# Will this change to a Trainium2 kernel pass its check?

The kernel runs 3 model parts in a row (fastc, vitl, phimoe) on the 8 cores of one Trainium2 chip. It is written with Tile and Bass and kept as a source tree under src/, which a build step joins into one file. The check builds it, runs it in the instruction-level simulator with the race detector on, and compares the outputs with a reference. The source before the change passes.

## The change

~~~diff
--- a/src/fastc/conv.py
+++ b/src/fastc/conv.py
@@ -92,7 +92,7 @@
         stay_warm(m, 7)
         done.pe = [f.mix_got, m.const.ident, m.const.pick, f.rows, f.pw1, f.diag, f.pw2, *m.arena.pairs[0:3]]
         done.act = [f.late.cols]
-        done.dve = [f.x, *s.own(), *s.xn, f.late.cols, f.mask]
+        done.dve = [f.x, *s.own(), f.late.cols, f.mask]
         done.pool = [s.rstd, s.mv, m.const.half]
         done.at(zero, f.u)
 
--- a/src/fastc/ffn.py
+++ b/src/fastc/ffn.py
@@ -44,6 +44,8 @@
             made = pe.did(last)
             if g in now:
                 join(m, f, done, x, g, made, tail)
+            if g == 0:
+                meanwhile.between()
         meanwhile.end()
         done.pe += [*up, *down, f.rows, m.const.ident, m.const.pick, f.hid, m.arena.pairs[2]]
         done.act += [columns.cols, f.hid]
--- a/src/fastc/start.py
+++ b/src/fastc/start.py
@@ -90,8 +90,10 @@
         for j in range(2):
             for g in range(2):
                 self.trig = act.did(nc.scalar.copy(out=f.trig[:, j, g, :, :], in_=f.angles[:, j, g, :].unsqueeze(1).to_broadcast([80, 4, 32])))
+    def between(self):
+        m, f = self.m, self.f
         for c, w in enumerate((f.wq, f.wk)):
-            act.did(nc.scalar.copy(out=f.wqk[:, :, :, c, :], in_=w[:, :, :].rearrange("p k (h c) -> p k h c", c=64)))
+            self.wqk = m.dve.did(m.nc.vector.tensor_copy(out=f.wqk[:, :, :, c, :], in_=w[:, :, :].rearrange("p k (h c) -> p k h c", c=64)))
     def end(self):
         m, f, nc, pe, act = self.m, self.f, self.m.nc, self.m.pe, self.m.act
         act.wait(f.late.turn(m, 0, line=act))
@@ -104,10 +106,10 @@
                 last = nc.tensor.transpose(ps[:, g * 80 : g * 80 + 80], f.trig[:, j, g, :, :].rearrange("p c n -> p (c n)"), m.const.ident[0:80, 0:80])
         act.wait(pe.did(last))
         act.did(nc.scalar.copy(out=f.trigT[:, :, :].rearrange("p j t -> p (j t)"), in_=m.arena.bank16(1)[:, 0 : 2 * OWN]))
-        pe.wait(act.now())
     def last(self, done):
         f, m = self.f, self.m
         done.pe += [f.early.rows, f.taps.rows, f.late.rows, f.trig]
-        done.act += [f.trig, f.angles, f.wqk, f.wq, f.wk, f.late.cols, f.trigT, m.arena.pairs[0]]
+        done.at(self.wqk, f.wqk, f.wq, f.wk)
+        done.act += [f.trig, f.angles, f.late.cols, f.trigT, m.arena.pairs[0]]
         done.at(self.made, f.diag, f.taps.cols, m.const.ident, m.const.minus, f.rot, f.qT, f.kT, f.V)
 
--- a/src/schedule.py
+++ b/src/schedule.py
@@ -38,7 +38,7 @@
     with opened(m, [c[:, :, :, :] for c in v.c_all], 2) as cc:
         conv(m, f)
         stream.start(10, 11)
-        ffn(m, f, f.x, "f2", f.f2up, f.f2down, Fold(m, v), then_out(m, f), 9, now=(0,))
+        ffn(m, f, f.x, "f2", f.f2up, f.f2down, Fold(m, v), then_out(m, f), 5, now=(0,))
         turn_out(m, f, 0)
         cc.send(to_next(f, v, 0))
         second_group(m, f)
--- a/src/vitl/fold.py
+++ b/src/vitl/fold.py
@@ -20,6 +20,8 @@
         dve.wait(zero)
         dve.did(nc.vector.memset(v.kT[64:65, :, :], 1.0))
         dve.did(nc.vector.memset(v.V[:, :, :, 64:65], 1.0))
+    def between(self):
+        pass
     def end(self):
         pass
     def last(self, done):
~~~

## Review

The diff alters release lists in conv.py and start.py, moves two copies from the scalar to the vector engine, drops a wait, and changes one number in schedule.py. What order do the lines of src/fastc/ffn.py give to the calls on meanwhile, the per-group loop, and the release lists, and what does the ninth argument set?

~~~text
$ cat -n src/fastc/ffn.py | sed -n '1,61p'
1	from src.common.consts import add_row
2	from src.common.engines import Banks, section
3	from src.common.names import ACT, ALU
4	from src.common.norms import Turner, in_turn
5	from src.common.warm import keep_warm
6	from src.fastc.config import GROUPS, HIDDEN, ROWS
7	def add_bias(m, out, rows, r, n):
8	    return m.nc.tensor.matmul(out, lhsT=rows[:, :], rhs=m.const.ident[:, r : r + 1].to_broadcast([128, n]), start=False, stop=True)
9	def up_tiles(m, f, up, tag, hT, banks):
10	    nc, pe, act, ticks = m.nc, m.pe, m.act, []
11	    for t in range(16):
12	        b, w, c = banks.take(), up[t * len(up) // 16], t * 128 % (HIDDEN // len(up))
13	        ps = m.arena.bank(b)[:, 0 : GROUPS * ROWS].rearrange("p (g t) -> p g t", g=GROUPS)
14	        for i, k in enumerate(in_turn(4)):
15	            pe.wait(hT[0][k], hT[1][k])
16	            last = nc.tensor.matmul(ps, lhsT=w[:, k, c : c + 128], rhs=f.hT[:, :, k, :], start=i == 0, stop=i == 3)
17	        act.wait(pe.did(last))
18	        ticks.append(act.did(nc.scalar.activation(out=f.hid[:, :, t, :], in_=ps, func=ACT.Silu, bias=f.cols(f"b_{tag}up", t))))
19	        banks.give(b, ticks[t])
20	    return ticks
21	def ffn(m, f, x, tag, up, down, meanwhile, tail, warm, now=(0, 1)):
22	    nc, pe, act, s = m.nc, m.pe, m.act, f.norm
23	    rows, columns = 16 // len(down), f.early if tag == "f1" else f.late
24	    row, at = f.row("b_" + tag + "down")
25	    with section(m, "ffn_" + tag) as done:
26	        meanwhile.before()
27	        turner, hT = Turner(m, done, f.hT, ROWS), []
28	        for g in range(GROUPS):
29	            turner.flip(lambda k: s.xn[g][:, 128 * k : 128 * k + 128], 4)
30	            done.at(pe.now(), s.xn[g])
31	            keep_warm(m, 3 if g else warm, 3)
32	            hT.append(turner.scaled(f.hT[:, g, :, :], 4, lambda k: f.cols("g_" + tag, k), lambda k: f.cols("b_" + tag, k), alone=g == 0))
33	        meanwhile.emit()
34	        hid = up_tiles(m, f, up, tag, hT, Banks(m, (0, 1, 2, 3)))
35	        meanwhile.later(hid[1])
36	        done.at(pe.now(), f.hT, m.arena.pairs[0], m.arena.pairs[1])
37	        done.at(act.now(), m.arena.pairs[0], m.arena.pairs[1])
38	        for g in range(GROUPS):
39	            ps = m.arena.bank(4 + g)[0:ROWS, :]
40	            add_row(m, ps, row, at, ROWS)
41	            for k in range(16):
42	                pe.wait(hid[k])
43	                last = nc.tensor.matmul(ps, lhsT=f.hid[:, g, k, :], rhs=down[k // rows][:, k % rows, :], start=False, stop=k == 15)
44	            made = pe.did(last)
45	            if g in now:
46	                join(m, f, done, x, g, made, tail)
47	        meanwhile.end()
48	        done.pe += [*up, *down, f.rows, m.const.ident, m.const.pick, f.hid, m.arena.pairs[2]]
49	        done.act += [columns.cols, f.hid]
50	        done.dve += [f.x, *s.own(), columns.cols]
51	        done.pool += [s.rstd, s.mv, m.const.half]
52	        meanwhile.last(done)
53	def join(m, f, done, x, g, made, tail):
54	    m.dve.wait(made)
55	    t = m.dve.did(m.nc.vector.scalar_tensor_tensor(f.x[:, g, :], m.arena.bank(4 + g)[0:ROWS, :], 0.5, x[:, g, :], ALU.mult, ALU.add))
56	    done.at(t, m.arena.pairs[2], x.tensor if hasattr(x, "tensor") else x)
57	    tail(done, g, t)
58	def then_norm(m, f, eps):
59	    def tail(done, g, tick):
60	        done.at(f.norm.norm(m, g, f.x[:, g, :], eps, tick), f.norm.xn[g])
61	    return tail
~~~

In ffn.py the ninth argument goes to keep_warm. Which calls surround the changed ffn call in src/schedule.py, and what order of phases do these lines set?

~~~text
$ cat -n src/schedule.py | sed -n '1,80p'
1	from src.common.exchange import aside, in_written_order, opened
2	from src.common.names import BF16
3	from src.common.stream import Stream, hold
4	from src.fastc import attend as fc_attend
5	from src.fastc.conv import conv
6	from src.fastc.config import EPS
7	from src.fastc.ffn import ffn, then_norm
8	from src.fastc.final import second_group, then_out, to_next, to_rows, turn_out
9	from src.fastc.qkv import queries_keys, to_heads, values, values_to_heads
10	from src.fastc.start import Meanwhile, load_small, start
11	from src.fastc.state import Fastc
12	from src.phimoe import attend as ph_attend
13	from src.phimoe.leave import leave, mix_to_all, y2_to_all
14	from src.phimoe.prepare import prepare
15	from src.phimoe.qkv import last_rows
16	from src.phimoe.qkv import to_rows as y1_to_rows
17	from src.phimoe.state import Phimoe
18	from src.vitl import attend as vl_attend
19	from src.vitl.enter import enter
20	from src.vitl.fold import Fold, fold_bias_now
21	from src.vitl.mlp import mlp, project
22	from src.vitl.state import Vitl
23	def fastc(m, f, v, h, stream):
24	    start(m, f, stream)
25	    ffn(m, f, f.xin, "f1", f.f1up, f.f1down, Meanwhile(m, f), then_norm(m, f, EPS), 3)
26	    with opened(m, [f.qT[0:64, :], f.kT[0:64, :]], 2) as cc:
27	        queries_keys(m, f)
28	        cc.send(*to_heads(f))
29	    with opened(m, [f.V[:, :, 0:64]], 3, "values") as cc:
30	        values(m, f)
31	        cc.send(*values_to_heads(f))
32	    stream.start(4, 5, 6, behind=(f.kT, f.V))
33	    with opened(m, [f.mix_got[0:84, :, :]], 1) as cc:
34	        fc_attend.attend(m, f)
35	        cc.send(fc_attend.to_owners(f))
36	    load_small(m, f, v, h)
37	    stream.start(7, 8, 9, behind=(f.mix_got,))
38	    with opened(m, [c[:, :, :, :] for c in v.c_all], 2) as cc:
39	        conv(m, f)
40	        stream.start(10, 11)
41	        ffn(m, f, f.x, "f2", f.f2up, f.f2down, Fold(m, v), then_out(m, f), 9, now=(0,))
42	        turn_out(m, f, 0)
43	        cc.send(to_next(f, v, 0))
44	        second_group(m, f)
45	        fold_bias_now(m, v)
46	        turn_out(m, f, 1)
47	        cc.send(to_next(f, v, 1))
48	def vitl(m, f, v, h, stream, y0_all):
49	    enter(m, v)
50	    stream.start(12, 13, behind=v.c_all)
51	    aside(m, (), *to_rows(f, y0_all))
52	    stream.start(14)
53	    v.load_late(m, y0_all)
54	    with opened(m, [v.mix_got[:, :, :]], 1) as cc:
55	        vl_attend.attend(m, v)
56	        cc.send(vl_attend.to_owners(v))
57	    m.nc.sync.dma_start(out=m.outs[0][:, :], in_=y0_all[:, :])
58	    project(m, v)
59	    with opened(m, [h.c_all[:, :, :]], 1) as cc:
60	        stream.start(15, behind=(v.mix_got,))
61	        mlp(m, v, h)
62	        cc.send(last_rows(h))
63	    stream.start(16, 17)
64	def phimoe(m, v, h):
65	    prepare(m, h)
66	    aside(m, (h.c_all,), y1_to_rows(v, h))
67	    with opened(m, [h.mix_all[:, :, :]], 1) as cc:
68	        ph_attend.attend(m, h)
69	        cc.send(mix_to_all(h))
70	    hold(m, (h.mix_all,))
71	    m.nc.sync.dma_start(out=m.outs[1][:, :].rearrange("(r p) f -> p r f", p=128), in_=h.y1_all[:, :, :])
72	    with opened(m, [h.y2_all[h.norm.p, :]], 1) as cc:
73	        leave(m, h)
74	        cc.send(y2_to_all(h))
75	    m.nc.sync.dma_start(out=m.outs[2][:, :], in_=h.y2_all[h.norm.p, :])
76	def run(m):
77	    y0_all = m.nc.dram_tensor("y0_all", [1280, 512], BF16)
78	    stream = Stream(m)
79	    f, v, h = Fastc(m, stream), Vitl(m, stream), Phimoe(m, stream)
80	    with in_written_order(m):
~~~

ffn.py takes section from src/common/engines.py. How do did, now, wait and at work, and which semaphores do they count on?

~~~text
$ cat -n src/common/engines.py | sed -n '1,51p'
1	from contextlib import contextmanager
2	class Line:
3	    def __init__(self, sem, engine):
4	        self.engine, self.sem, self.n, self.seen = engine, sem, 0, {}
5	    def did(self, ins):
6	        ins.then_inc(self.sem, 1)
7	        self.n += 1
8	        return self, self.n
9	    def wait(self, *ticks):
10	        for tick in ticks:
11	            if tick is None:
12	                continue
13	            line, n = tick
14	            if self.seen.get(line, 0) < n:
15	                self.engine.wait_ge(line.sem, n)
16	                self.seen[line] = n
17	    def now(self):
18	        return self, self.n
19	class Done:
20	    def __init__(self):
21	        self.pe, self.act, self.dve, self.pool, self.more = [], [], [], [], {}
22	    def at(self, tick, *tensors):
23	        line, n = tick
24	        self.more.setdefault((line.sem, n), []).extend(tensors)
25	@contextmanager
26	def section(m, name):
27	    lines = {"pe": m.pe, "act": m.act, "dve": m.dve, "pool": m.pool}
28	    for line in lines.values():
29	        line.n, line.seen = 0, {}
30	    done, table = Done(), {}
31	    with m.tc.tile_critical(name=name, done=table):
32	        yield done
33	        for key, line in lines.items():
34	            tensors = getattr(done, key)
35	            assert line.n > 0 or not tensors, (name, key)
36	            if line.n:
37	                table.setdefault((line.sem, line.n), []).extend(whole(t) for t in tensors)
38	        for key, tensors in done.more.items():
39	            table.setdefault(key, []).extend(whole(t) for t in tensors)
40	def whole(t):
41	    return t[(slice(None),) * len(t.shape)]
42	class Banks:
43	    def __init__(self, m, banks):
44	        self.m, self.banks, self.turn, self.free = m, banks, 0, {}
45	    def take(self):
46	        b = self.banks[self.turn % len(self.banks)]
47	        self.turn += 1
48	        self.m.pe.wait(self.free.get(b))
49	        return b
50	    def give(self, b, tick):
51	        self.free[b] = tick
~~~

ffn.py, schedule.py and engines.py showed that section restarts every Line count and that the ninth ffn argument goes to keep_warm. They did not show the rest of Meanwhile in start.py. What do its later, end and last methods order?

~~~text
$ cat -n src/fastc/start.py | sed -n '75,112p'
75	    def emit(self):
76	        m, f, nc, dve = self.m, self.f, self.m.nc, self.m.dve
77	        for k in range(4):
78	            for j in range(TAPS):
79	                dve.did(nc.vector.tensor_scalar(f.diag[:, k, j, :], m.const.ident[:, :], f.taps("taps", 4 * j + k), None, ALU.mult))
80	        zero = [dve.did(nc.vector.memset(t, 0.0)) for t in (f.rot[:, :], f.qT[:, :], f.kT[:, :])][-1]
81	        dve.wait(zero)
82	        dve.did(nc.vector.memset(f.kT[64:65, :], 1.0))
83	        dve.did(nc.vector.memset(f.V[:, :, 64:65], 1.0))
84	        for a in (0, 64):
85	            dve.did(nc.vector.tensor_copy(out=f.rot[a : a + 32, a + 32 : a + 64], in_=m.const.ident[a : a + 32, a : a + 32]))
86	            dve.did(nc.vector.tensor_copy(out=f.rot[a + 32 : a + 64, a : a + 32], in_=m.const.minus[a + 32 : a + 64, a + 32 : a + 64]))
87	        self.made = dve.now()
88	    def later(self, tick):
89	        m, f, nc, act = self.m, self.f, self.m.nc, self.m.act
90	        for j in range(2):
91	            for g in range(2):
92	                self.trig = act.did(nc.scalar.copy(out=f.trig[:, j, g, :, :], in_=f.angles[:, j, g, :].unsqueeze(1).to_broadcast([80, 4, 32])))
93	        for c, w in enumerate((f.wq, f.wk)):
94	            act.did(nc.scalar.copy(out=f.wqk[:, :, :, c, :], in_=w[:, :, :].rearrange("p k (h c) -> p k h c", c=64)))
95	    def end(self):
96	        m, f, nc, pe, act = self.m, self.f, self.m.nc, self.m.pe, self.m.act
97	        act.wait(f.late.turn(m, 0, line=act))
98	        c = f.late.at["b_pw1"] + 4
99	        act.did(nc.scalar.mul(f.late.cols[:, c : c + 4], f.late.cols[:, c : c + 4], 0.5))
100	        pe.wait(self.trig)
101	        for j in range(2):
102	            ps = m.arena.bank16(1)[:, j * OWN : (j + 1) * OWN]
103	            for g in range(2):
104	                last = nc.tensor.transpose(ps[:, g * 80 : g * 80 + 80], f.trig[:, j, g, :, :].rearrange("p c n -> p (c n)"), m.const.ident[0:80, 0:80])
105	        act.wait(pe.did(last))
106	        act.did(nc.scalar.copy(out=f.trigT[:, :, :].rearrange("p j t -> p (j t)"), in_=m.arena.bank16(1)[:, 0 : 2 * OWN]))
107	        pe.wait(act.now())
108	    def last(self, done):
109	        f, m = self.f, self.m
110	        done.pe += [f.early.rows, f.taps.rows, f.late.rows, f.trig]
111	        done.act += [f.trig, f.angles, f.wqk, f.wq, f.wk, f.late.cols, f.trigT, m.arena.pairs[0]]
112	        done.at(self.made, f.diag, f.taps.cols, m.const.ident, m.const.minus, f.rot, f.qT, f.kT, f.V)
~~~

Those lines showed end finishing with a PE wait on the scalar count, later holding the copies of wq and wk, and last releasing wqk on the scalar count. What writes and reads s.xn in conv.py, and where else in that section are its tiles released?

~~~text
$ cat -n src/fastc/conv.py | sed -n '1,80p'
1	from src.common.consts import add_row
2	from src.common.engines import Banks, section
3	from src.common.names import ACT, ALU
4	from src.common.norms import Turner, in_turn
5	from src.common.warm import keep_warm, stay_warm
6	from src.fastc.config import EPS, GROUPS, HALO, ROWS, TAPS, WINDOW
7	def project(m, f, done, key, w, hT, order):
8	    nc, pe, dve, made = m.nc, m.pe, m.dve, []
9	    for g in range(GROUPS):
10	        add_row(m, m.arena.bank(4 + g)[0:ROWS, :], *f.row(key), ROWS)
11	    for g in range(GROUPS):
12	        ps, ticks = m.arena.bank(4 + g)[0:ROWS, :], hT(g)
13	        for n, k in enumerate(order):
14	            pe.wait(ticks[k])
15	            last = nc.tensor.matmul(ps, lhsT=f.hT[:, g, k, :], rhs=w[:, k, :], start=False, stop=n == 3)
16	        made.append(pe.did(last))
17	    def add(g):
18	        dve.wait(made[g])
19	        t = dve.did(nc.vector.tensor_tensor(f.x[:, g, :], m.arena.bank(4 + g)[0:ROWS, :], f.x[:, g, :], ALU.add))
20	        if key == "b_pw2":
21	            done.at(t, m.arena.pairs[2])
22	        return f.x[:, g, :], t
23	    out = f.norm.norm_both(m, [lambda: add(0), lambda: add(1)], EPS)
24	    for g in range(GROUPS if key == "b_pw2" else 0):
25	        done.at(out[g], f.norm.xn[g])
26	    return out
27	def gated(m, f, hT):
28	    nc, pe, act, dve = m.nc, m.pe, m.act, m.dve
29	    gates, values, (rows, at) = Banks(m, (0, 1)), Banks(m, (2, 3)), f.row("b_pw1")
30	    for t in range(4):
31	        b = [gates.take(), values.take()]
32	        ps = [m.arena.bank(i)[:, 0:WINDOW] for i in b]
33	        nc.tensor.matmul(ps[1], lhsT=rows[:, t * 128 : t * 128 + 128], rhs=m.const.pick[:, at, 0:WINDOW], start=True, stop=False)
34	        for j, c in ((0, 512 + t * 128), (1, t * 128)):
35	            out = ps[j].rearrange("p (g t) -> p g t", g=GROUPS)
36	            for n, k in enumerate(in_turn(4)):
37	                pe.wait(hT[0][k], hT[1][k])
38	                last = nc.tensor.matmul(out, lhsT=f.pw1[:, k, c : c + 128], rhs=f.hT[:, :, k, :], start=j == 0 and n == 0, stop=n == 3)
39	            ready = pe.did(last)
40	            if j == 0:
41	                act.wait(ready)
42	                gate = act.did(nc.scalar.activation(out=f.gate[:, t, :], in_=ps[0], func=ACT.Tanh, scale=0.5, bias=f.gate_bias(t)))
43	                gates.give(b[0], gate)
44	        dve.wait(ready, gate)
45	        made = dve.did(nc.vector.scalar_tensor_tensor(f.u[:, t, HALO : HALO + WINDOW], f.gate[:, t, :], 1.0, ps[1], ALU.add, ALU.mult))
46	        values.give(b[1], made)
47	    dve.wait(made)
48	    for side, c in ((0, HALO), (1, WINDOW)):
49	        made = dve.did(nc.vector.tensor_scalar(f.u[:, :, c : c + HALO], f.u[:, :, c : c + HALO], f.mask[:, side : side + 1], None, ALU.mult))
50	    return made
51	def conv(m, f):
52	    nc, pe, act, dve, pool, s = m.nc, m.pe, m.act, m.dve, m.pool, f.norm
53	    xn_block = lambda g: lambda k: s.xn[g][:, 128 * k : 128 * k + 128]
54	    with section(m, "conv") as done:
55	        turner = Turner(m, done, f.hT, ROWS)
56	        for c in (slice(0, HALO), slice(HALO + WINDOW, 224)):
57	            zero = pool.did(nc.gpsimd.memset(f.u[:, :, c], 0.0))
58	        def turned_mix(g):
59	            turner.flip(lambda k: f.mix_got[:, g, 128 * k : 128 * k + 128], 4)
60	            return turner.plain(f.hT[:, g, :, :], 4)
61	        xn = project(m, f, done, "b_o", f.wo, turned_mix, in_turn(4))
62	        done.at(pe.now(), f.wo)
63	        keep_warm(m, 7)
64	        hT = []
65	        for g in range(GROUPS):
66	            turner.flip(xn_block(g), 4, xn[g])
67	            keep_warm(m, 3 if g else 6)
68	            hT.append(turner.scaled(f.hT[:, g, :, :], 4, lambda k: f.cols("g_c", k), lambda k: f.cols("b_c", k), alone=g == 0))
69	        made = gates = gated(m, f, hT)
70	        done.at(act.now(), f.gate, m.arena.pairs[0])
71	        keep_warm(m, 2, 5)
72	        pe.wait(made, zero)
73	        conved = []
74	        for g in range(GROUPS):
75	            for t in range(4):
76	                ps = m.arena.bank(4 + g)[:, t * 128 : t * 128 + 128]
77	                for j in range(TAPS):
78	                    c = g * ROWS + j
79	                    last = nc.tensor.matmul(ps, lhsT=f.u[:, t, c : c + 128], rhs=f.diag[:, t, j, :], start=j == 0, stop=j == TAPS - 1)
80	            conved.append((m.arena.bank(4 + g)[0:ROWS, :], pe.did(last)))
~~~

Lines 24 and 25 of conv.py release xn at out[g] only for the key b_pw2. The lines shown stop before the end of conv. Which norm follows conved, who turns xn before the last project, and what is the complete release list?

~~~text
$ cat -n src/fastc/conv.py | sed -n '78,97p'
78	                    c = g * ROWS + j
79	                    last = nc.tensor.matmul(ps, lhsT=f.u[:, t, c : c + 128], rhs=f.diag[:, t, j, :], start=j == 0, stop=j == TAPS - 1)
80	            conved.append((m.arena.bank(4 + g)[0:ROWS, :], pe.did(last)))
81	        xn = s.norm_both(m, [lambda: conved[0], lambda: conved[1]], EPS)
82	        keep_warm(m, 4)
83	        def turned_dw(g):
84	            turner.flip(xn_block(g), 4, xn[g])
85	            keep_warm(m, 2, 3)
86	            return turner.scaled(f.hT[:, g, :, :], 4, lambda k: f.cols("g_dw", k), lambda k: f.cols("b_dw", k), ACT.Silu)
87	        done.at(pe.now(), f.u)
88	        done.at(gates, f.gate, f.u, m.arena.pairs[1])
89	        pe.wait(xn[1])
90	        project(m, f, done, "b_pw2", f.pw2, turned_dw, range(4))
91	        done.at(pe.now(), f.hT)
92	        stay_warm(m, 7)
93	        done.pe = [f.mix_got, m.const.ident, m.const.pick, f.rows, f.pw1, f.diag, f.pw2, *m.arena.pairs[0:3]]
94	        done.act = [f.late.cols]
95	        done.dve = [f.x, *s.own(), *s.xn, f.late.cols, f.mask]
96	        done.pool = [s.rstd, s.mv, m.const.half]
97	        done.at(zero, f.u)
~~~

The diff drops s.xn from the vector list of conv; conv.py line 95 is the removed late release. In norms.py, which engine writes xn, what tick does norm_both return, and which waits do Turner and scaled place?

~~~text
$ cat -n src/common/norms.py | sed -n '1,80p'
1	from src.common.names import ACT, ALU, BF16, F32
2	class Norm:
3	    def __init__(self, m, name, rows, groups, width, offset, first=0):
4	        self.rows, self.groups, self.width, self.p = rows, groups, width, slice(first, first + rows)
5	        self.parts = max(1, width // 512)
6	        at = m.arena.at
7	        self.stats = at(name + "_stats", [128, groups, self.parts, 6], F32, offset)
8	        offset += (groups * self.parts * 24 + 31) // 32 * 32
9	        self.mv = at(name + "_mv", [128, groups, 2], F32, offset)
10	        self.rstd = at(name + "_rstd", [128, groups], F32, offset + 32)
11	        self.xn = [at(f"{name}_xn{g}", [128, width], BF16, offset + 64 + 2 * width * g) for g in range(groups)]
12	    def clear(self, m):
13	        return m.pool.did(m.nc.gpsimd.memset(self.mv[:, :, :], 1.0))
14	    def part(self, m, g, c, x, ready):
15	        m.dve.wait(ready)
16	        self.last = m.dve.did(m.nc.vector.bn_stats(out=self.stats[self.p, g, c, :], in_=x))
17	    def measure(self, m, g, eps):
18	        nc, dve, pool, p = m.nc, m.dve, m.pool, self.p
19	        dve.wait(self.last)
20	        dve.wait(dve.did(nc.vector.bn_aggr(out=self.mv[p, g, :], in_=self.stats[p, g, :, :])))
21	        pool.wait(dve.did(nc.vector.tensor_scalar(self.mv[p, g, 1:2], self.mv[p, g, 1:2], eps, None, ALU.add)))
22	        return pool.did(nc.gpsimd.tensor_tensor(self.rstd[:, g : g + 1], self.mv[:, g, 1:2], m.const.half[:, 0:1], ALU.pow))
23	    def rows_of(self, g):
24	        return self.mv[self.p, g, 0:1], self.rstd[self.p, g : g + 1]
25	    def apply(self, m, g, x, eps, root=None):
26	        m.dve.wait(root or self.measure(m, g, eps))
27	        return m.dve.did(m.nc.vector.tensor_scalar(self.xn[g][self.p, :], x, *self.rows_of(g), ALU.subtract, ALU.mult))
28	    def norm(self, m, g, x, eps, ready):
29	        self.part(m, g, 0, x, ready)
30	        return self.apply(m, g, x, eps)
31	    def norm_both(self, m, made, eps):
32	        x0, t = made[0]()
33	        self.part(m, 0, 0, x0, t)
34	        root = self.measure(m, 0, eps)
35	        x1, t1 = made[1]()
36	        first = self.apply(m, 0, x0, eps, root)
37	        self.part(m, 1, 0, x1, t1)
38	        return [first, self.apply(m, 1, x1, eps)]
39	    def own(self):
40	        return [self.stats, self.mv, self.rstd]
41	def in_turn(tiles, alone=False):
42	    half = tiles // 2
43	    return list(range(tiles)) if alone else [k for j in range(half) for k in (half + j, j)]
44	class Turner:
45	    def __init__(self, m, done, home, rows, p=None):
46	        self.m, self.done, self.home, self.rows, self.p, self.free = m, done, home, rows, p or slice(0, 128), [None, None]
47	        self.pitch = self.p.stop - self.p.start
48	    def flip(self, src, tiles, xn=None):
49	        m, half, ticks = self.m, tiles // 2, []
50	        for i in range(2):
51	            m.pe.wait(xn, self.free[i])
52	            for j in range(half):
53	                to = m.arena.bank16(6 + i)[:, j * self.pitch : (j + 1) * self.pitch]
54	                t = m.nc.tensor.transpose(to, src(i * half + j), m.const.ident[self.p, self.p])
55	            ticks.append(m.pe.did(t))
56	        self.flipped = ticks
57	        return ticks
58	    def _bank(self, i, half):
59	        return self.m.arena.bank16(6 + i)[:, 0 : half * self.pitch].rearrange("p (k t) -> p k t", t=self.pitch)
60	    def plain(self, out, tiles, cols=None):
61	        m, half, ticks, cols = self.m, tiles // 2, [], cols or slice(0, self.rows)
62	        for i, line in enumerate((m.act, m.dve)):
63	            line.wait(self.flipped[i])
64	            src, dst = self._bank(i, half)[:, :, cols], out[:, i * half : (i + 1) * half, :]
65	            self.free[i] = line.did(m.nc.scalar.copy(out=dst, in_=src) if i == 0 else m.nc.vector.tensor_copy(out=dst, in_=src))
66	            ticks += [self.free[i]] * half
67	            self.done.at(self.free[i], m.arena.pairs[3], self.home)
68	        return ticks
69	    def scaled(self, out, tiles, gain, bias, func=ACT.Identity, alone=False):
70	        m, half, ticks = self.m, tiles // 2, []
71	        for i in range(2):
72	            by_act = i == 0 or alone or func != ACT.Identity
73	            line = m.act if by_act else m.dve
74	            line.wait(self.flipped[i])
75	            for j in range(half):
76	                k, src = i * half + j, self._bank(i, half)[:, j, 0 : self.rows]
77	                if by_act:
78	                    t = m.nc.scalar.activation(out=out[:, k, :], in_=src, func=func, scale=gain(k), bias=bias(k))
79	                else:
80	                    t = m.nc.vector.tensor_scalar(out[:, k, :], src, gain(k), bias(k), ALU.mult, ALU.add)
~~~

In norms.py lines 25 to 38 show both xn writes on the vector engine, and out[1] as the last of them. In src/fastc/state.py, where do wqk, wq and wk lie?

~~~text
$ cat -n src/fastc/state.py | sed -n '1,67p'
1	from src.common.columns import Columns
2	from src.common.names import BF16, F32
3	from src.common.norms import Norm
4	from src.fastc.config import BCAST, BROW, COLS, DIAG, GROUPS, HALO, HT, MASK, MIX, NORM, OWN, ROWS, S, TAPS, TRIG, WINDOW, X
5	KEYS_EARLY = ["g_f1", "b_f1", "b_f1up"]
6	KEYS = ["g_a", "b_a", "g_c", "b_c", "b_pw1", "g_dw", "b_dw", "g_f2", "b_f2", "b_f2up"]
7	ROW_KEYS = ["b_f1down", "b_v", "b_o", "b_pw1", "b_pw2", "b_f2down"]
8	class Fastc:
9	    def __init__(self, m, stream):
10	        at, i = m.arena.at, m.ins
11	        v = lambda k: i["fastc_" + k]
12	        self.early = Columns(m, "fc_early", [(k, v(k)) for k in KEYS_EARLY], COLS)
13	        self.late = Columns(m, "fc", [(k, v(k)) for k in KEYS], COLS + 384, spare=8)
14	        self.taps = Columns(m, "fc_taps", [("taps", v("taps").rearrange("j f -> (j f)"))], COLS + 1024)
15	        self.rows = at("fc_rows", [128, 2, 512], BF16, BROW)
16	        self.row_at = {k: (32 * (j % 4), j // 4) for j, k in enumerate(ROW_KEYS)}
17	        self.bc = {k: at("fc_bc_" + k, [ROWS, 512], BF16, BCAST + 1024 * j) for j, k in enumerate(["g_out", "b_out"])}
18	        self.x = at("fc_x", [ROWS, GROUPS, 512], F32, X)
19	        self.norm = Norm(m, "fc_n", ROWS, GROUPS, 512, NORM)
20	        self.hT = at("fc_hT", [128, GROUPS, 4, ROWS], BF16, HT)
21	        self.diag = at("fc_diag", [128, 4, TAPS, 128], BF16, DIAG)
22	        self.angles = at("fc_angles", [80, 2, 2, 32], BF16, BCAST + 3072)
23	        self.trig = at("fc_trig", [80, 2, 2, 4, 32], BF16, BCAST + 2048)
24	        self.trigT = at("fc_trigT", [128, 2, OWN], BF16, TRIG)
25	        self.rot = at("fc_rot", [128, 128], BF16, TRIG + 640)
26	        self.mask = at("fc_mask", [128, 2], F32, MASK)
27	        self.xin = at("fc_xin", [ROWS, GROUPS, 512], BF16, S)
28	        self.hid = at("fc_hid", [128, GROUPS, 16, ROWS], BF16, S + 2048)
29	        self.raw = at("fc_raw", [128, 2, 320], BF16, S)
30	        self.straight = at("fc_straight", [128, 2, 2 * OWN], BF16, S + 2560)
31	        self.turned = at("fc_turned", [128, 2, 2 * OWN], BF16, S + 3840)
32	        self.wqk = at("fc_wqk", [128, 4, 8, 2, 64], BF16, S + 8192)
33	        self.qk = at("fc_qk", [128, 8, OWN], BF16, S + 16384)
34	        self.v = [at(f"fc_v{j}", [80, 8, 64], BF16, S + 18944 + 1024 * j) for j in range(2)]
35	        self.qT = at("fc_qT", [128, HALO + 1280 + HALO], BF16, S + 20992)
36	        self.kT = at("fc_kT", [128, 1280], BF16, S + 23584)
37	        self.V = at("fc_V", [128, 10, 66], BF16, S + 26144)
38	        self.rest = at("fc_rest", [128, 2, 128], BF16, S + 27488)
39	        self.PT = [at(f"fc_PT{j}", [128, 10 * WINDOW + 48], BF16, S + 3456 * j) for j in range(2)]
40	        self.part = at("fc_part", [128, 10, 2], F32, S + 28000)
41	        self.rinv = at("fc_rinv", [ROWS, 4], F32, S + 28128)
42	        self.mix_send = at("fc_mix_send", [ROWS, 8, GROUPS, 64], BF16, MIX)
43	        self.mix_got = at("fc_mix_got", [128, GROUPS, 512], BF16, MIX + 2048)
44	        self.gate = at("fc_gate", [128, 4, WINDOW], F32, S)
45	        self.u = at("fc_u", [128, 4, 224], BF16, S + 2688)
46	        self.y0 = [at(f"fc_y0{j}", [ROWS, 512], BF16, S + 8192 + 1024 * j) for j in range(2)]
47	        self.cT = [at(f"fc_cT{j}", [128, 4, 80], BF16, MIX + 2112 + 640 * j) for j in range(2)]
48	        add = stream.add
49	        self.f1up = [add(f"f1up{j}", 0, 4096 * j, v("w_f1up")[:, 512 * j : 512 * j + 512]) for j in range(4)]
50	        self.f1down = [add(f"f1down{j}", 1, 4096 * j, v("w_f1down")[512 * j : 512 * j + 512, :]) for j in range(4)]
51	        self.wq, self.wk, self.wv, self.wo = (add("fc_w" + c, 2, 4096 * j, v("w_" + c)) for j, c in enumerate("qkvo"))
52	        self.pw1, self.pw2 = add("pw1", 3, 0, v("w_pw1")), add("pw2", 3, 8192, v("w_pw2"))
53	        self.f2up = [add("f2up", 4, 0, v("w_f2up"))]
54	        self.f2down = [add("f2down", 5, 0, v("w_f2down"))]
55	    def cols(self, key, k=0):
56	        return (self.early if key in KEYS_EARLY else self.late)(key, k)
57	    def qk_bias(self, h):
58	        c = self.late.n - 8 + h
59	        return self.late.cols[:, c : c + 1]
60	    def gate_bias(self, t):
61	        return self.cols("b_pw1", 4 + t)
62	    def row_in(self, key):
63	        p, c = self.row_at[key]
64	        return self.rows[p : p + 1, c, :]
65	    def row(self, key):
66	        p, c = self.row_at[key]
67	        return self.rows[:, c, :], p // 32
~~~

state.py shows wqk at S+8192. The section function in engines.py hands a table of semaphore counts to tile_critical, and the question of release stays open. Which pages in docs/ describe done and the critical section?

~~~text
$ grep -rnE 'tile_critical.*done|done=|\bdone\b.*(semaphore|count|tensor)' docs
(library or docs, not printed)
~~~

The search pointed to docs/trainium-docs/programming-models/02-tile.md, lines 118 to 160, for done. What must a done table cover, and how does an engine then wait on entry to the next section?

~~~text
$ cat -n docs/trainium-docs/programming-models/02-tile.md | sed -n '118,170p'
(library or docs, not printed)
~~~

For a section with done=, the Tile page at lines 118 to 170 says that code after the section which depends on what the body did with a tile in the table waits until every key holding that tile is reached, and that a body instruction waits for earlier work on its operands. Which tiles does qkv.py read and write after the f1 section?

~~~text
$ cat -n src/fastc/qkv.py | sed -n '1,68p'
1	from src.common.consts import add_row
2	from src.common.engines import section
3	from src.common.exchange import swap
4	from src.common.names import ACT, ALU
5	from src.common.norms import Turner, in_turn
6	from src.common.warm import keep_warm
7	from src.fastc.config import GROUPS, HALO, OWN, OWN_ROWS, ROWS
8	from src.fastc.ffn import add_bias
9	HALF = OWN // 2
10	def queries_keys(m, f):
11	    nc, pe, act, dve, s = m.nc, m.pe, m.act, m.dve, f.norm
12	    first = f.late.n - 8
13	    with section(m, "queries_keys") as done:
14	        turner, raw_in, rot_in, sent = Turner(m, done, f.hT, ROWS), {}, {}, {}
15	        def project(g, i, hT):
16	            pe.wait(raw_in.get((g - 1, i)))
17	            for a in range(4):
18	                ps = m.arena.bank(i)[:, a * HALF : (a + 1) * HALF]
19	                for n, k in enumerate(in_turn(4, g == 0)):
20	                    pe.wait(hT[k])
21	                    nc.tensor.matmul(ps, lhsT=f.wqk[:, k, 4 * i + a, :, :].rearrange("p c e -> p (c e)"), rhs=f.hT[:, g, k, OWN_ROWS[g]], start=n == 0, stop=False)
22	                last = add_bias(m, ps, f.late.rows, first + 4 * i + a, HALF)
23	            act.wait(pe.did(last), rot_in.get((g - 1, i)))
24	            raw_in[g, i] = act.did(nc.scalar.copy(out=f.raw[:, i, :], in_=m.arena.bank(i)[:, 0 : 4 * HALF]))
25	        def rotate(g, i):
26	            ps, heads = m.arena.bank(2 + i)[:, 0 : 4 * HALF], [128, 4, HALF]
27	            pe.wait(raw_in[g, i], rot_in.get((g - 1, i)))
28	            turned = pe.did(nc.tensor.matmul(ps, lhsT=f.rot[:, :], rhs=f.raw[:, i, :], start=True, stop=True))
29	            cos, sin = (f.trigT[:, c, HALF * g : HALF * g + HALF].unsqueeze(1).to_broadcast(heads) for c in range(2))
30	            by_head = lambda t: t.rearrange("p (a t) -> p a t", a=4)
31	            dve.wait(raw_in[g, i])
32	            straight = dve.did(nc.vector.tensor_tensor(by_head(f.straight[:, i, :]), by_head(f.raw[:, i, :]), cos, ALU.mult))
33	            dve.wait(turned)
34	            rot_in[g, i] = dve.did(nc.vector.tensor_tensor(by_head(f.turned[:, i, :]), by_head(ps), sin, ALU.mult))
35	            dve.wait(straight, rot_in[g, i])
36	            out = f.qk[:, 4 * i : 4 * i + 4, HALF * g : HALF * g + HALF]
37	            sent[g, i] = dve.did(nc.vector.tensor_tensor(out, by_head(f.straight[:, i, :]), by_head(f.turned[:, i, :]), ALU.add))
38	        for g in range(GROUPS):
39	            turner.flip(lambda k: s.xn[g][:, 128 * k : 128 * k + 128], 4)
40	            keep_warm(m, 2 if g else 5, 4)
41	            hT = turner.scaled(f.hT[:, g, :, :], 4, lambda k: f.cols("g_a", k), lambda k: f.cols("b_a", k), alone=g == 0)
42	            project(g, 0, hT)
43	            project(g, 1, hT)
44	            rotate(g, 0)
45	            rotate(g, 1)
46	        done.pe = [*s.xn, f.late.rows, m.const.ident, m.const.pick, f.hT, f.wqk, f.rot, f.raw, *m.arena.pairs[0:3]]
47	        done.act = [f.raw, f.late.cols, m.arena.pairs[0]]
48	        done.dve = [f.late.cols, f.trigT, f.raw, f.straight, f.turned, f.qk, m.arena.pairs[1]]
49	def values(m, f):
50	    nc, pe, act = m.nc, m.pe, m.act
51	    with section(m, "values") as done:
52	        for g in range(GROUPS):
53	            ps = m.arena.bank(4 + g)[0:HALF, :]
54	            add_row(m, ps, *f.row("b_v"), HALF)
55	            for k in range(4):
56	                last = nc.tensor.matmul(ps, lhsT=f.hT[:, g, k, OWN_ROWS[g]], rhs=f.wv[:, k, :], start=False, stop=k == 3)
57	            act.wait(pe.did(last))
58	            act.did(nc.scalar.copy(out=f.v[g][:, :, :].rearrange("p s c -> p (s c)"), in_=ps))
59	        act.did(nc.scalar.activation(out=f.rinv[:, 1:2], in_=m.const.half[0:84, 0:1], func=ACT.Exp))
60	        done.pe = [m.const.pick, f.rows, f.hT, f.wv, m.arena.pairs[2]]
61	        done.act = [*f.v, f.rinv, m.const.half, m.arena.pairs[2]]
62	def to_heads(f):
63	    return (swap(f.qT[0:64, HALO : HALO + 1280].rearrange("p (r t) -> p r t", t=OWN), f.qk[0:64, :, :], "R p S t -> S p R t"),
64	            swap(f.kT[0:64, :].rearrange("p (r t) -> p r t", t=OWN), f.qk[64:128, :, :], "R p S t -> S p R t"))
65	def values_to_heads(f):
66	    return (swap(f.V[0:HALF, 0:8, 0:64], f.v[0][:, :, :], "R p S c -> S p R c"),
67	            swap(f.V[HALF:128, 0:8, 0:64], f.v[1][0:48, :, :], "R p S c -> S p R c"),
68	            swap(f.V[:, 8:10, 0:64], f.v[1][48:HALF, :, :], "R (j p) S c -> S (R p) j c", p=16))
~~~

qkv.py lines 16 to 48 showed PE reading wqk and rewriting pairs[0] and the vector engine reading trigT, all tiles that f1 lists. The scope of wq and wk as DMA targets is still open. Which section of stream.py loads a slot, and what do its waits depend on?

~~~text
$ cat -n src/common/stream.py | sed -n '1,31p'
1	from src.common.engines import section, whole
2	from src.common.names import BF16
3	SLOT = 16384
4	RING = 8
5	RING_AT = 61440
6	def hold(m, tensors):
7	    if tensors:
8	        m.nc.sync.keepalive_nop([m.nc.sync.lower_ap(whole(t)) for t in tensors])
9	class Stream:
10	    def __init__(self, m):
11	        self.m, self.loads = m, {}
12	    def add(self, name, slot, inner, src):
13	        t = self.place(name, slot, inner, src.shape[0] // 128, src.shape[1])
14	        self.load(name, slot, t, [(t[:, :, :], src.rearrange("(k p) n -> p k n", p=128))])
15	        return t
16	    def place(self, name, slot, inner, k, n):
17	        return self.m.arena.at(name, [128, k, n], BF16, RING_AT + (slot % RING) * SLOT + inner)
18	    def load(self, name, slot, tensor, moves):
19	        self.loads.setdefault(slot, []).append((name, tensor, moves))
20	    def start(self, *slots, behind=()):
21	        with section(self.m, "load") as done:
22	            hold(self.m, behind)
23	            self.emit(done, *slots)
24	            next(iter(done.more.values())).extend(behind)
25	    def emit(self, done, *slots):
26	        for s in slots:
27	            for name, tensor, moves in self.loads.pop(s):
28	                sem = self.m.tc.alloc_semaphore("in_" + name)
29	                for out, src in moves:
30	                    self.m.nc.sync.dma_start(out=out, in_=src).then_inc(sem, 16)
31	                done.more[(sem, 16 * len(moves))] = [tensor]
~~~

stream.py waits through listed tiles. The uses of xn in the printed lines of conv.py and in the flip of ffn.py are the flips in conv.py 66 and 84, the applies behind lines 23 and 81, and the flip in ffn.py 29. No unordered pair was found there. The dimension limit of a vector tensor_copy stays open. Does the changed kernel pass?

## Verdict

1. The change moves the wq and wk copies from ACT (start.py 93-94) to DVE after join of group 0, drops the closing PE wait (107), releases xn[0] of conv earlier, and shortens f2's keep_warm.
2. wqk, wq, wk: ACT's final count released them; now the DVE tick of the second copy does, and one engine gives both ticks in order. PE reads wqk in queries_keys (qkv.py 21) behind the wait Tile adds for that key. The stream loads of wq and wk wait for nothing in f1, so DVE has no cycle.
3. Dropped wait: nothing follows it on PE in the body. ACT's read of bank 1 (106) is covered because pairs[0] and trigT stay in done.act; qkv.py rewrites pairs[0] and reads trigT under those keys.
4. xn: conv.py 25 still lists out[g]. norms.py 35-38 writes xn[0] after DVE waited for made[1], behind both PE flips; out[1] is DVE's last tick. f2's flips wait per tile.
5. Fold and Meanwhile both have between; schedule.py makes the two ffn calls.
6. Open: the dimension limit of the DVE copy with three free dimensions. The early wqk key weighs most and comes out ordered.

Forecast: passes.

## The check

~~~text
tile_stack_fastc_vitl_phimoe.py: 35 modules, 1525 lines
Relative error of output 0 in the simulator: 3.694e-03
Relative error of output 1 in the simulator: 4.542e-03
Relative error of output 2 in the simulator: 5.460e-03
1 passed
~~~

## What the pass rests on

The check passed with all three outputs compared. The copy with three free dimensions, left open before, was accepted. conv.py line 25 is now likely the one release that covers DVE's last xn writes. Does the race detector compare instruction times, or the orders that semaphores set?

~~~text
$ grep -rnE 'RaceCondition|race detector|vector clock|happens.before' docs
(library or docs, not printed)
~~~

For PSUM, 02-psum.md 206 has the simulator's detector flag two engines that touch one bank and quadrant with no order between them. conv.py line 25 is the key left for xn once *s.xn is gone from done.dve. Does PE's flip in f2 race with DVE's apply when that key no longer names a DVE tick?

After the change, conv.py line 25 is where conv's xn release names DVE's out[g] tick, since *s.xn left done.dve. Tile makes PE's flip of xn[g] in f2 (ffn.py 29) wait for that tick. Keyed on PE's own count instead, the flip keeps at most the wait for both add ticks, through pairs[2] when Fold turns bank 5, and apply (norms.py 27) writes xn after those adds. PE should then read xn while DVE may still write it, a data race that the old done.dve entry would have covered.

~~~diff
--- a/src/fastc/conv.py
+++ b/src/fastc/conv.py
@@ -22,7 +22,7 @@
         return f.x[:, g, :], t
     out = f.norm.norm_both(m, [lambda: add(0), lambda: add(1)], EPS)
     for g in range(GROUPS if key == "b_pw2" else 0):
-        done.at(out[g], f.norm.xn[g])
+        done.at(pe.now(), f.norm.xn[g])
     return out
 def gated(m, f, hT):
     nc, pe, act, dve = m.nc, m.pe, m.act, m.dve
~~~

Data race: the race detector should report a RaceCondition on fc_n_xn0 or fc_n_xn1, between DVE's tensor_scalar in conv (norms.py 27) and PE's transpose in f2 (norms.py 54).

~~~text
tile_stack_fastc_vitl_phimoe.py: 35 modules, 1525 lines
E   concourse.bass_interp.WorkerRaceCondition: Worker process crashed during simulation: 1 (exit code 1), 2 (exit code 1), 3 (exit code 1), 4 (exit code 1), 5 (exit code 1), 6 (exit code 1), 7 (exit code 1), 8 (exit code 1)
E   Worker 1 raised bass_rust.RaceCondition: Single-core race (core 0)
E   READ(timed_kernel/fc_n_xn0_116) without proper synchronization with prior op WRITE(timed_kernel/fc_n_xn0_116) which is DVE instruction #167, but this READ is only synchronized with DVE instructions through #166.
E   Prior Instruction I-1814 : DVE TensorScalarPtr wait:S[did_pool]>=26 out=[dt.bfloat16@timed_kernel/fc_n_xn0_116_set:[[512, 84], [1, 512]]] in=[dt.float32@timed_kernel/fc_x_112_set:[[1024, 84], [1, 512]], dt.float32@timed_kernel/fc_n_mv_114_set:[[4, 84], [1, 1]], dt.float32@timed_kernel/fc_n_rstd_115_set:[[2, 84], [1, 1]]] op0=AluOpType.subtract reverse0=False op1=AluOpType.mult reverse1=False apply_transpose=False is_tensor_scalar_addr=False is_scalar_tensor_tensor=False is_tensor_tensor_scan=False negate_second_output=False  update:S[did_dve]++1 layer=timed_kernel
E   Current Instruction I-1870 :  PE Matmult wait:S[did_act]>=104 out=[dt.bfloat16@banks67_set:[[2048, 128], [1, 128]]] in=[dt.bfloat16@timed_kernel/ident_94_set:[[128, 128], [1, 128]], dt.bfloat16@timed_kernel/fc_n_xn0_116_set:[[512, 128], [1, 128]]] start_tensor_calc=True stop_tensor_calc=True is_transpose=True tile_size=(128, 128) tile_position=(0, 0)  layer=timed_kernel
E   Prior WRITE AP: PhysicalAccessPattern(ap=[[512, 84], [1, 512]], offset=0, dtype=dt.bfloat16, dynamic_ap_info=None, memref='timed_kernel/fc_n_xn0_116', memsetref='timed_kernel/fc_n_xn0_116_set', shape_register=None, bass_ap=None)
E   Current READ AP: PhysicalAccessPattern(ap=[[512, 128], [1, 128]], offset=0, dtype=dt.bfloat16, dynamic_ap_info=None, memref='timed_kernel/fc_n_xn0_116', memsetref='timed_kernel/fc_n_xn0_116_set', shape_register=None, bass_ap=None)
E   Shadow view of prior WRITE:47
E   Shadow view of current READ:68
E   Prior Instruction Traceback:
E     File "test_sim_stack_fastc_vitl_phimoe.py", line 1161, in test_tile_stack_fastc_vitl_phimoe
E       _rtest()
E     File "test_sim_stack_fastc_vitl_phimoe.py", line 867, in test_tile_stack_fastc_vitl_phimoe
E       _ret = tile_stack_fastc_vitl_phimoe_kernel(tc, ins, outs)
E     File "src/main.py:12, in tile_stack_fastc_vitl_phimoe_kernel
E       schedule__run(common_machine__Machine(tc, ins, outs))
E     File "src/schedule.py:81, in schedule__run
E       schedule__fastc(m, f, v, h, stream)
E     File "src/schedule.py:39, in schedule__fastc
E       fastc_conv__conv(m, f)
E     File "src/fastc/conv.py:90, in fastc_conv__conv
E       fastc_conv__project(m, f, done, "b_pw2", f.pw2, turned_dw, range(4))
E     File "src/fastc/conv.py:23, in fastc_conv__project
E       out = f.norm.norm_both(m, [lambda: add(0), lambda: add(1)], fastc_config__EPS)
E     File "src/common/norms.py:36, in norm_both
E       first = self.apply(m, 0, x0, eps, root)
E     File "src/common/norms.py:27, in apply
E       return m.dve.did(m.nc.vector.tensor_scalar(self.xn[g][self.p, :], x, *self.rows_of(g), common_names__ALU.subtract, common_names__ALU.mult))
E   Current Instruction Traceback:
E     File "test_sim_stack_fastc_vitl_phimoe.py", line 1161, in test_tile_stack_fastc_vitl_phimoe
E       _rtest()
E     File "test_sim_stack_fastc_vitl_phimoe.py", line 867, in test_tile_stack_fastc_vitl_phimoe
E       _ret = tile_stack_fastc_vitl_phimoe_kernel(tc, ins, outs)
E     File "src/main.py:12, in tile_stack_fastc_vitl_phimoe_kernel
E       schedule__run(common_machine__Machine(tc, ins, outs))
E     File "src/schedule.py:81, in schedule__run
E       schedule__fastc(m, f, v, h, stream)
E     File "src/schedule.py:41, in schedule__fastc
E       fastc_ffn__ffn(m, f, f.x, "f2", f.f2up, f.f2down, vitl_fold__Fold(m, v), fastc_final__then_out(m, f), 5, now=(0,))
E     File "src/fastc/ffn.py:29, in fastc_ffn__ffn
...
E     File "src/common/norms.py:54, in flip
E       t = m.nc.tensor.transpose(to, src(i * half + j), m.const.ident[self.p, self.p])
E   caused by RuntimeError: in instruction I-1870: OpDebugInfo(OpDebugInfoData { op_name: None, tensorizer_id: None, filename: Some("tile_stack_fastc_vitl_phimoe.py"), lineno: Some(242), bass_funcname: Some("common_norms__Turner.flip"), kernel_name: Some("test_tile_stack_fastc_vitl_phimoe:timed_kernel"), 
E   (The other workers' errors are in this exception's `raised`, and on stderr.)
1 failed
~~~

## Why

After the change, conv.py line 25 still lists xn[g] at DVE's tick out[g] on the semaphore did_dve, so f2's PE flip (ffn.py line 29) follows the apply at norms.py line 27 although *s.xn has left done.dve. The try that listed xn at PE's count instead failed with RaceCondition on fc_n_xn0: PE's transpose was synchronized with DVE only through #166, while the write was #167. The runs do not isolate the rest: the moved copies with the wqk, wq and wk release at self.wqk, the dropped PE wait in start.py, or the smaller keep_warm number in schedule.py. In these runs, f2's flip held where conv's xn release included the DVE tick of the apply that writes xn last, and raced where that release named PE's count alone.

Read before the verdict: src/fastc/ffn.py:1-61, src/schedule.py:1-80, src/common/engines.py:1-51, src/fastc/start.py:75-112, src/fastc/conv.py:1-80, src/fastc/conv.py:78-97, src/common/norms.py:1-80, src/fastc/state.py:1-67, docs/trainium-docs/programming-models/02-tile.md:118-170, src/fastc/qkv.py:1-68, src/common/stream.py:1-31.
